# Will this change to a Trainium2 kernel pass its check?

The kernel runs 3 model parts in a row (nemotron, olmoe, olmo) on the 8 cores of one Trainium2 chip. It is written with Tile and Bass and kept as a source tree under src/, which a build step joins into one file. The check builds it, runs it in the instruction-level simulator with the race detector on, and compares the outputs with a reference. The source before the change passes.

## The change

~~~diff
--- a/src/nemotron/constants.py
+++ b/src/nemotron/constants.py
@@ -3,11 +3,10 @@
 from src.common.pipeline import ByHand
 from src.nemotron.config import FF_T, MASKED, ROT, T, TH, TQ
 def ones_under(L):
-    on, done = ByHand(L.tc, "ones", "first", "second"), {}
-    for tile, engine, signal in zip(L.x, (L.nc.vector, L.nc.gpsimd), (on.first, on.second)):
-        ones_pairs(engine, tile[TH : TH + 1].rearrange("p a f -> p (a f)")).then_inc(signal, 1)
-        done[signal, 1] = [tile]
-    return done
+    on = ByHand(L.tc, "ones", "written")
+    for tile in L.x:
+        ones_pairs(L.nc.vector, tile[TH : TH + 1].rearrange("p a f -> p (a f)")).then_inc(on.written, 1)
+    return {(on.written, 1 + b): [tile] for b, tile in enumerate(L.x)}
 def make_selectors(L):
     L.idc = L.attention.tile([TH + 1, 2, TH], BF16, "idc")
     for a in range(2):
--- a/src/nemotron/weights.py
+++ b/src/nemotron/weights.py
@@ -8,7 +8,7 @@
 def load_inputs(L):
     nc, ins, x_area, early = L.nc, L.ins, L.area("x"), L.area("early")
     L.b_row = early.tile([128, D // XB], BF16, "b_row")
-    clear(nc.vector, L.b_row[:])
+    clear(nc.gpsimd, L.b_row[:])
     L.x = [x_area.tile([TH + 1, 2, D // XB], BF16, f"x{b}") for b in range(XB)]
     x = ins["x"].rearrange("(a p) (b f) -> b p a f", p=TH, b=XB)
     loads = [Load(tile, x[b], into=tile[0:TH]) for b, tile in enumerate(L.x)]
--- a/src/schedule.py
+++ b/src/schedule.py
@@ -7,8 +7,8 @@
 from src.olmoe.plan import Olmoe
 def run(program):
     first, second, third = (layer(program, out) for layer, out in zip((Nemotron, Olmoe, Olmo), program.outs))
+    program.constants.build()
     nemotron.load_inputs(first)
-    program.constants.build()
     olmoe.read_rank(second)
     nemotron.start(first)
     nemotron.attend(first)
~~~

## Review

The diff moves the ones row of x1 from nc.gpsimd to nc.vector, where that of x0 already is, counts both on one semaphore, moves the b_row clear to nc.gpsimd, and builds program.constants before load_inputs. This look asks what src/nemotron/constants.py holds around ones_under.

~~~text
$ cat -n src/nemotron/constants.py | sed -n '1,70p'
1	from src.common.base import ALU, BF16, CORES, F32
2	from src.common.constants import causal, fold, ones_pairs, select
3	from src.common.pipeline import ByHand
4	from src.nemotron.config import FF_T, MASKED, ROT, T, TH, TQ
5	def ones_under(L):
6	    on, done = ByHand(L.tc, "ones", "first", "second"), {}
7	    for tile, engine, signal in zip(L.x, (L.nc.vector, L.nc.gpsimd), (on.first, on.second)):
8	        ones_pairs(engine, tile[TH : TH + 1].rearrange("p a f -> p (a f)")).then_inc(signal, 1)
9	        done[signal, 1] = [tile]
10	    return done
11	def make_selectors(L):
12	    L.idc = L.attention.tile([TH + 1, 2, TH], BF16, "idc")
13	    for a in range(2):
14	        L.nc.gpsimd.tensor_copy(L.idc[0:TH, a, :], L.ident[0:TH, 0:TH])
15	def make_constants(L):
16	    nc = L.nc
17	    L.gb = {k: (L.keep if k == "up" else L.attention).tile([128, 128], BF16, f"gb_{k}") for k in ("k", "q", "v", "up")}
18	    L.cols = L.keep.tile([128, 2, 128], BF16, "cols")
19	    L.diag = L.attention.tile([128, 2, TH], BF16, "diag")
20	    for t in (L.gb["k"], L.cols, L.diag, L.gb["q"]):
21	        nc.gpsimd.memset(t[:], 0.0)
22	    L.mask = L.attention.tile([128, 2, TH], BF16, "mask")
23	    causal(nc, L.mask[:], MASKED)
24	    L.rot = L.attention.tile([128, 128], BF16, "rot")
25	    L.neg_rot = L.attention.tile([128, 128], BF16, "neg_rot")
26	    for t, hi, lo in ((L.rot, -1.0, 1.0), (L.neg_rot, 1.0, -1.0)):
27	        nc.gpsimd.memset(t[:], 0.0)
28	        for rows, fill, base in ((slice(0, 32), hi, ROT), (slice(32, 64), lo, 0)):
29	            select(nc, t[rows, :], t[rows, :], [[-1, 128]], ALU.not_equal, 1, base, fill)
30	def make_late_constants(L):
31	    nc = L.nc
32	    L.v = L.attention.tile([128, 2, 128], BF16, "v")
33	    nc.gpsimd.memset(L.v[:], 0.0)
34	    nc.gpsimd.memset(L.gb["v"][:], 0.0)
35	    L.unit_cols = L.mid.tile([128, 2, 128], BF16, "unit_cols")
36	    nc.gpsimd.memset(L.unit_cols[:], 0.0)
37	    nc.gpsimd.memset(L.unit_cols[:, 0, 0:1], 1.0)
38	    nc.gpsimd.memset(L.unit_cols[:, 1, 1:2], 1.0)
39	    nc.gpsimd.memset(L.gb["up"][:], 0.0)
40	def make_selections(L):
41	    L.pick = L.keep.tile([128, FF_T], F32, "pick")
42	    fold(L.nc, L.pick[:], L.ident[:, 0 : 2 * FF_T], "p (k q) -> p k q", q=2)
43	    L.odd_even = L.keep.tile([2 * CORES, 2], BF16, "odd_even")
44	    fold(L.nc, L.odd_even[:], L.ident[0 : 2 * CORES, 0 : 2 * CORES], "p (k q) -> p q k", q=2)
45	def double_trig(L):
46	    nc = L.nc
47	    nc.gpsimd.tensor_copy(L.trig2[:], L.trig[:].unsqueeze(2).to_broadcast([2 * TQ, T // TQ, 2, ROT]))
48	    L.rope_base = L.attention.tile([128, 2, T], BF16, "rope_base")
49	    nc.gpsimd.memset(L.rope_base[64:128, 0, :], 1.0)
50	    nc.gpsimd.memset(L.rope_base[64:128, 1, :], 0.0)
~~~

Those lines show ones_under with two counters on two engines before the change, each listed at 1. This look asks how src/nemotron/weights.py uses the returned dictionary and orders the x loads and b_row.

~~~text
$ cat -n src/nemotron/weights.py | sed -n '1,70p'
1	from src.common.base import BF16, CORES
2	from src.common.constants import LN_EXP, clear
3	from src.common.stream import Load, Loads
4	from src.nemotron.config import CHUNK, D, DOWN_LOADS, HEADS, KT, NO, ROT, T, TH, TQ, XB, XC
5	from src.nemotron.constants import ones_under
6	def by_partition(w):
7	    return w.rearrange("(b p c) f -> p b c f", b=XB, p=128)
8	def load_inputs(L):
9	    nc, ins, x_area, early = L.nc, L.ins, L.area("x"), L.area("early")
10	    L.b_row = early.tile([128, D // XB], BF16, "b_row")
11	    clear(nc.vector, L.b_row[:])
12	    L.x = [x_area.tile([TH + 1, 2, D // XB], BF16, f"x{b}") for b in range(XB)]
13	    x = ins["x"].rearrange("(a p) (b f) -> b p a f", p=TH, b=XB)
14	    loads = [Load(tile, x[b], into=tile[0:TH]) for b, tile in enumerate(L.x)]
15	    L.stream.issue("nemotron_x", loads, beside=lambda: ones_under(L))
16	    L.trig = early.tile([2 * TQ, T // TQ, ROT], BF16, "trig")
17	    L.trig2 = early.tile([2 * TQ, T // TQ, 2, ROT], BF16, "trig2")
18	    L.junk = early.tile([TH, 1024], BF16, "junk")
19	    L.g1 = L.attention.tile([128, KT], BF16, "g1")
20	    g_a, b_a = ins["g_a"][:].rearrange("(b p c) -> p b c", b=XB, p=128), ins["b_a"][:].rearrange("(b f) -> b f", b=XB)
21	    angles = [ins[name].rearrange("(q s) f -> q s f", q=TQ) for name in ("cos", "sin")]
22	    L.stream.aside(
23	        [Load(L.g1, g_a, into=L.g1[:].rearrange("p (b c) -> p b c", b=XB)), Load(L.b_row, b_a, into=L.b_row[0:XB])]
24	        + [Load(L.trig, src, into=L.trig[i * TQ : (i + 1) * TQ]) for i, src in enumerate(angles)]
25	    )
26	    nc.scalar.preload_act_table_set(LN_EXP)
27	def second_norm(L):
28	    L.gb2_rows = rows = L.mid.tile([KT, 2, 128], BF16, "gb2_rows")
29	    source = {name: L.ins[name][:].rearrange("(k p) -> k p", p=128) for name in ("g_m", "b_m")}
30	    return [Load(rows, source[name], into=rows[:, i, :]) for i, name in enumerate(("g_m", "b_m"))]
31	def k_q_v(L):
32	    kv, q, loads = L.area("kv"), L.area("q"), Loads()
33	    w_k, w_q, w_v = (by_partition(L.ins[name]) for name in ("w_k", "w_q", "w_v"))
34	    cuts = [divmod(4 * k, XC) for k in range(KT // 4)]
35	    L.w_k = [loads.take(kv, f"w_k{b}", w_k[:, b]) for b in range(XB)]
36	    L.w_q = [loads.take(q, f"w_q{k}", w_q[:, b, c : c + 4]) for k, (b, c) in enumerate(cuts)]
37	    L.w_v = [loads.take(kv, f"w_v{b}", w_v[:, b]) for b in range(XB)]
38	    return loads
39	def out_proj(L):
40	    area, w_o, loads = L.area("o"), L.ins["w_o"].rearrange("(r h p) f -> h p r f", r=CORES, h=HEADS), Loads()
41	    L.w_o = [loads.take(area, f"w_o{h}", w_o[h]) for h in range(HEADS)]
42	    return loads
43	def up_proj(L, *cuts):
44	    w_up, loads = L.ins["w_up"].rearrange("(r n p) f -> n p r f", r=CORES, n=NO), Loads()
45	    for n, lo, hi in cuts:
46	        tile = loads.take(L.up, f"w_up{n}_{lo}", w_up[n][:, lo:hi])
47	        L.w_up |= {(n, r): tile[:, r - lo] for r in range(lo, hi)}
48	    return loads
49	def down_proj(L):
50	    area, w_down, loads = L.area("down"), L.ins["w_down"].rearrange("(i p) f -> p i f", p=128), Loads()
51	    L.w_down = {}
52	    for cuts, (q0, q1) in DOWN_LOADS:
53	        for lo, hi in zip(cuts, cuts[1:]):
54	            tile = loads.take(area, f"w_down{q0}_{lo}", w_down[:, lo:hi, q0 * CHUNK : q1 * CHUNK])
55	            for i in range(lo, hi):
56	                L.w_down |= {(i, q): tile[:, i - lo, (q - q0) * CHUNK : (q - q0 + 1) * CHUNK] for q in range(q0, q1)}
57	    return loads
~~~

The lines of src/nemotron/constants.py import causal, fold, ones_pairs and select from src.common.constants. This look asks what ones_pairs emits, and what program.constants.build may emit if defined there.

~~~text
$ cat -n src/common/constants.py | sed -n '1,80p'
1	from concourse import mybir
2	from src.common.arena import TOP, Span
3	from src.common.base import ALU, AX, BF16, CORES, F32
4	from src.common.routes import STEP
5	LN_EXP = "natural_log_exp_and_others"
6	SILU = "silu_and_others"
7	def select(nc, out, in_, pattern, op, mult, base=0, fill=0.0):
8	    nc.gpsimd.affine_select(
9	        out=out, in_=in_, pattern=pattern, compare_op=op, fill=fill, base=base, channel_multiplier=mult
10	    )
11	def diagonal(nc, out, value=1.0):
12	    nc.gpsimd.memset(out, 0.0)
13	    select(nc, out, out, [[-1, out.shape[1]]], ALU.not_equal, 1, fill=value)
14	def causal(nc, out, masked):
15	    nc.gpsimd.memset(out, 0.0)
16	    steps = [[0, n] for n in out.shape[1:-1]] + [[-1, out.shape[-1]]]
17	    select(nc, out, out, steps, ALU.is_ge, 1, fill=masked)
18	def fold(nc, out, ident, pattern, **sizes):
19	    with nc.allow_low_precision(reason="0/1 entries"):
20	        nc.vector.tensor_reduce(out=out, in_=ident.rearrange(pattern, **sizes), axis=AX.X, op=ALU.add)
21	def clear(engine, out):
22	    engine.memset(out.bitcast(F32), 0.0)
23	def ones_pairs(engine, out):
24	    return engine.memset(out.bitcast(mybir.dt.uint32), 0x3F803F80)
25	OWN = 16
26	SPAN = Span(TOP - 2784, 2784)
27	class Constants:
28	    def __init__(self, nc, area):
29	        self.nc = nc
30	        self.ones = area.tile([128, 128], BF16, "ones")
31	        self.zeros = area.tile([128, 512], BF16, "zeros")
32	        self.ident = area.tile([128, 128], BF16, "ident")
33	        self.ident_f = area.tile([128, 128], F32, "ident_f")
34	        self.ones_f = area.tile([128, 128], F32, "ones_f")
35	        self.squares = self.ident, self.ident_f, self.ones, self.ones_f
36	        self.rowsel = area.tile([128, OWN, STEP], BF16, "rowsel")
37	    def build(self):
38	        self.nc.vector.memset(self.ones[:], 1.0)
39	        clear(self.nc.vector, self.zeros[:])
40	        diagonal(self.nc, self.ident[:])
41	    def build_rows(self):
42	        self.nc.gpsimd.memset(self.rowsel[:], 0.0)
43	        fold(self.nc, self.rowsel[:, :, 0], self.ident[:], "p (r a) -> p a r", r=CORES)
44	    def build_float(self):
45	        self.nc.gpsimd.memset(self.ones_f[:], 1.0)
46	        diagonal(self.nc, self.ident_f[:])
~~~

Those lines showed build's memsets and affine_select touching tiles made in the constructor, and ones_pairs as one memset of the slice that it is given. This look asks how issue, beside and aside in src/common/stream.py use the dictionary of ones_under.

~~~text
$ cat -n src/common/stream.py | sed -n '1,80p'
1	from collections import Counter
2	from typing import NamedTuple
3	from src.common.base import BF16
4	from src.common.order import wait_for
5	LANES = 10
6	class Load(NamedTuple):
7	    tile: object
8	    src: object
9	    into: object = None
10	    piece: int | None = None
11	SHORT = 4096
12	class Loads(list):
13	    def take(self, area, name, src, piece=None):
14	        tile = area.tile([*src.shape], BF16, name)
15	        self.append(Load(tile, src, piece=piece))
16	        return tile
17	    def matrix(self, area, name, weights, n, piece=None):
18	        return self.take(area, name, weights.rearrange("(p k) c -> p k c", k=n), piece)
19	def short(loads):
20	    return [one._replace(piece=SHORT) for one in loads]
21	class Stream:
22	    def __init__(self, tc):
23	        self.tc, self.issued = tc, 0
24	        self.lanes = [tc.alloc_semaphore(f"lane{k}") for k in range(LANES)]
25	        self.latest = {}
26	    def aside(self, loads):
27	        for one in loads:
28	            self.tc.nc.scalar.dma_start(out=one.tile[:] if one.into is None else one.into, in_=one.src)
29	    def issue(self, name, loads, after=(), beside=dict):
30	        sync, done, count = self.tc.nc.sync, {}, Counter()
31	        with self.tc.tile_critical(name=f"load_{name}", done=done) as section:
32	            done |= beside()
33	            for entry in loads:
34	                together = entry if isinstance(entry, list) else [entry]
35	                lane = self.lanes[self.issued % LANES]
36	                self.issued += 1
37	                if count[lane]:
38	                    sync.wait_ge(lane, count[lane])
39	                for one in together:
40	                    into = one.tile[:] if one.into is None else one.into
41	                    cut = {} if one.piece is None else {"max_dma_last_dim": one.piece}
42	                    sync.dma_start(out=into, in_=one.src, **cut).then_inc(lane, 16)
43	                count[lane] += 16 * len(together)
44	                landed = {one.tile[:].tensor.name: one.tile for one in together}
45	                done[lane, count[lane]] = self.latest[lane] = [*landed.values()]
46	        wait_for(self.tc, section, after, "DMA engines reserved for the exchange")
~~~

Both versions of ones_under go through L.x, which has XB tiles. This look asks what XB is and who reads L.x in src/nemotron.

~~~text
$ grep -rnE 'XB\b|L\.x\b|b_row|first\.x\b' src
src/nemotron/norm1.py:7:from src.nemotron.config import C_COLS, D, EPS, FF_T, KT, N_DVE, ON_ACT, ROT, T, TH, TQ, XB, XC
src/nemotron/norm1.py:10:    row = L.b_row[:].rearrange("b (p c) -> b c p", c=XC)
src/nemotron/norm1.py:11:    places = [ps[:, c * XB : (c + 1) * XB] for c in range(XC)]
src/nemotron/norm1.py:12:    side_by_side(L.nc, places, [(row[:, c, :], L.ident[:, 0:XB]) for c in range(XC)])
src/nemotron/norm1.py:14:        out=L.u[:, :, 193].rearrange("p (b c) -> p b c", b=XB), in_=ps[:, 0:KT].rearrange("p (c b) -> p b c", b=XB)
src/nemotron/norm1.py:21:    nc.vector.reduce_sum(out=c_sum[:], in_=L.x[0][0:TH, :, 0:C_COLS], axis=AX.X)
src/nemotron/norm1.py:37:    view = [x[:].rearrange("t a (p c) -> t a c p", c=XC) for x in L.x]
src/nemotron/norm1.py:65:            src, total, bias = L.x[1][0:TH, a, D // XB - n_act :], L.ac[:, i, a : a + 1], L.neg_c[:, a : a + 1]
src/nemotron/norm1.py:72:            nc.vector.bn_stats(out=L.st[:, a, c, :], in_=L.x[c // 3][0:TH, a, c % 3 * 512 : (c % 3 + 1) * 512])
src/nemotron/config.py:16:XB = 2
src/nemotron/config.py:17:XC = KT // XB
src/nemotron/constants.py:7:    for tile, engine, signal in zip(L.x, (L.nc.vector, L.nc.gpsimd), (on.first, on.second)):
src/nemotron/weights.py:4:from src.nemotron.config import CHUNK, D, DOWN_LOADS, HEADS, KT, NO, ROT, T, TH, TQ, XB, XC
src/nemotron/weights.py:7:    return w.rearrange("(b p c) f -> p b c f", b=XB, p=128)
src/nemotron/weights.py:10:    L.b_row = early.tile([128, D // XB], BF16, "b_row")
src/nemotron/weights.py:11:    clear(nc.vector, L.b_row[:])
src/nemotron/weights.py:12:    L.x = [x_area.tile([TH + 1, 2, D // XB], BF16, f"x{b}") for b in range(XB)]
src/nemotron/weights.py:13:    x = ins["x"].rearrange("(a p) (b f) -> b p a f", p=TH, b=XB)
src/nemotron/weights.py:14:    loads = [Load(tile, x[b], into=tile[0:TH]) for b, tile in enumerate(L.x)]
src/nemotron/weights.py:20:    g_a, b_a = ins["g_a"][:].rearrange("(b p c) -> p b c", b=XB, p=128), ins["b_a"][:].rearrange("(b f) -> b f", b=XB)
src/nemotron/weights.py:23:        [Load(L.g1, g_a, into=L.g1[:].rearrange("p (b c) -> p b c", b=XB)), Load(L.b_row, b_a, into=L.b_row[0:XB])]
src/nemotron/weights.py:35:    L.w_k = [loads.take(kv, f"w_k{b}", w_k[:, b]) for b in range(XB)]
src/nemotron/weights.py:37:    L.w_v = [loads.take(kv, f"w_v{b}", w_v[:, b]) for b in range(XB)]
src/nemotron/oproj.py:10:    columns = lambda me: L.x[me // 4][0:TH, :, 384 * (me % 4) : 384 * (me % 4 + 1)]
~~~

The earlier lines left open where layer areas lie and what L.area("early") and "x" share with. This look asks which lines in src place areas and spans named x or early.

~~~text
$ grep -rnE 'early|"x"|Span\(|SPAN|Constants\(|def area|alloc_semaphore|ByHand\(' src
src/main.py:2:from src.common.constants import SPAN
src/main.py:12:    SPAN,
src/main.py:13:    nemotron=(nemotron_plan.SPANS, nemotron_plan.BANKS),
src/main.py:14:    olmoe=(olmoe_plan.SPANS, olmoe_plan.BANKS),
src/main.py:15:    olmo=(olmo_plan.SPANS, olmo_plan.BANKS),
src/nemotron/config.py:28:WARM = {"x": 80, "c": 6, "halves": 5, "heads": 4, "last_head": 10, "w_o": 26, "up": 44}
src/nemotron/schedule.py:10:    L.keep_warm("x")
src/nemotron/constants.py:6:    on, done = ByHand(L.tc, "ones", "first", "second"), {}
src/nemotron/plan.py:4:SPANS = {
src/nemotron/plan.py:5:    "x": Span(0, 12288),
src/nemotron/plan.py:6:    "u": Span(12288, 9984),
src/nemotron/plan.py:7:    "kv": Span(22272, 12288),
src/nemotron/plan.py:8:    "q": Span(34560, 18432),
src/nemotron/plan.py:9:    "o": Span(52992, 18432),
src/nemotron/plan.py:10:    "up": Span(71424, 55296),
src/nemotron/plan.py:11:    "early": Span(163584, 6656),
src/nemotron/plan.py:12:    "heads": Span(170240, 8544),
src/nemotron/plan.py:13:    "down": Span(126720, 55296, ("early", "heads")),
src/nemotron/plan.py:14:    "keep": Span(182016, 1472),
src/nemotron/plan.py:15:    "mid": Span(183488, 7264),
src/nemotron/plan.py:16:    "attention": Span(190752, 10816),
src/nemotron/plan.py:17:    "mix": Span(0, 9216, ("x",)),
src/nemotron/plan.py:18:    "x2": Span(12288, 9216, ("u",)),
src/nemotron/plan.py:19:    "h2": Span(22272, 9984, ("kv",)),
src/nemotron/plan.py:20:    "rows2": Span(34560, 3456, ("q",)),
src/nemotron/plan.py:21:    "hidden": Span(38016, 12192, ("q",)),
src/nemotron/plan.py:22:    "sums": Span(52992, 18432, ("o",)),
src/nemotron/plan.py:23:    "results": Span(0, 4160, ("mix",)),
src/nemotron/plan.py:24:    "late": Span(177920, 4096, ("down",)),
src/nemotron/plan.py:25:    "more_late": Span(206464, 1024),
src/nemotron/weights.py:9:    nc, ins, x_area, early = L.nc, L.ins, L.area("x"), L.area("early")
src/nemotron/weights.py:10:    L.b_row = early.tile([128, D // XB], BF16, "b_row")
src/nemotron/weights.py:13:    x = ins["x"].rearrange("(a p) (b f) -> b p a f", p=TH, b=XB)
src/nemotron/weights.py:16:    L.trig = early.tile([2 * TQ, T // TQ, ROT], BF16, "trig")
src/nemotron/weights.py:17:    L.trig2 = early.tile([2 * TQ, T // TQ, 2, ROT], BF16, "trig2")
src/nemotron/weights.py:18:    L.junk = early.tile([TH, 1024], BF16, "junk")
src/nemotron/ffn.py:13:    early, late = order[:-LATE_UP], order[-LATE_UP:]
src/nemotron/ffn.py:18:    for j, (n, r) in enumerate(early):
src/nemotron/qkv.py:26:    yield "early"
src/common/layer.py:11:        self.constants = Constants(tc.nc, arena.area("constants"))
(113 lines in all)
~~~

The stream lines showed issue naming its section and no engine list. This look asks which docs lines describe tile_critical and done.

~~~text
$ grep -rnE 'tile_critical|done=' docs
(library or docs, not printed)
~~~

The grep pointed to docs/trainium-docs/programming-models/02-tile.md lines 118 to 160 for done. This look asks what those say about two keys of one semaphore and about increments in order.

~~~text
$ cat -n docs/trainium-docs/programming-models/02-tile.md | sed -n '112,172p'
(library or docs, not printed)
~~~

The grep for L.x and b_row named src/nemotron/norm1.py as a reader of both; src/nemotron/oproj.py line 10 takes L.x too. This look asks which instructions there read row TH of x and rows of b_row, and on which engines.

~~~text
$ cat -n src/nemotron/norm1.py | sed -n '1,80p'
1	from src.common.activations import scale_rows
2	from src.common.base import ACT, ALU, AX, BF16, F32, over_last, over_middle
3	from src.common.matmul import side_by_side
4	from src.common.norms import Moments, sum_squares
5	from src.common.pipeline import move_scaled
6	from src.common.rows import to_all_partitions
7	from src.nemotron.config import C_COLS, D, EPS, FF_T, KT, N_DVE, ON_ACT, ROT, T, TH, TQ, XB, XC
8	def bias1(L):
9	    ps = L.bank("b_a")
10	    row = L.b_row[:].rearrange("b (p c) -> b c p", c=XC)
11	    places = [ps[:, c * XB : (c + 1) * XB] for c in range(XC)]
12	    side_by_side(L.nc, places, [(row[:, c, :], L.ident[:, 0:XB]) for c in range(XC)])
13	    L.nc.scalar.copy(
14	        out=L.u[:, :, 193].rearrange("p (b c) -> p b c", b=XB), in_=ps[:, 0:KT].rearrange("p (c b) -> p b c", b=XB)
15	    )
16	def center_rows(L):
17	    nc = L.nc
18	    c_sum = L.attention.tile([TH, 2], F32, "c_sum")
19	    c16 = L.attention.tile([TH, 2], BF16, "c16")
20	    L.neg_c = L.keep.tile([TH, 2], F32, "neg_c")
21	    nc.vector.reduce_sum(out=c_sum[:], in_=L.x[0][0:TH, :, 0:C_COLS], axis=AX.X)
22	    nc.vector.tensor_scalar(out=c16[:], in0=c_sum[:], scalar1=1.0 / C_COLS, scalar2=None, op0=ALU.mult)
23	    nc.vector.tensor_scalar(out=L.neg_c[:], in0=c16[:], scalar1=-1.0, scalar2=None, op0=ALU.mult)
24	    cr = L.bank("c_row")
25	    places = [cr[TH : TH + 1, a * TH : (a + 1) * TH] for a in range(2)]
26	    side_by_side(nc, places, [(c16[:, a : a + 1], L.ident[0:TH, 0:TH]) for a in range(2)])
27	    nc.vector.tensor_scalar(
28	        out=L.idc[TH : TH + 1].rearrange("p a t -> p (a t)"), in0=cr[TH : TH + 1, 0:T],
29	        scalar1=-1.0, scalar2=None, op0=ALU.mult,
30	    )
31	def norm1_transposed(L):
32	    nc = L.nc
33	    L.u = L.area("u").tile([128, KT, 208], BF16, "u")
34	    L.g1f = L.attention.tile([128, KT], F32, "g1f")
35	    nc.scalar.copy(out=L.g1f[:], in_=L.g1[:])
36	    nc.gpsimd.tensor_copy(L.u[:, :, 192], L.g1[:])
37	    view = [x[:].rearrange("t a (p c) -> t a c p", c=XC) for x in L.x]
38	    for j0 in range(0, KT, 2):
39	        pair = j0 // 2
40	        ps = L.bank("xt", pair % 7)
41	        tiles = [(j0 + i // 2, i % 2) for i in range(4)]
42	        side_by_side(
43	            nc, [ps[:, i * TH : (i + 1) * TH] for i in range(4)],
44	            [(view[j // XC][:, a, j % XC, :], L.idc[:, a, :]) for j, a in tiles],
45	        )
46	        if pair in ON_ACT:
47	            for j in (j0, j0 + 1):
48	                nc.scalar.activation(
49	                    out=L.u[:, j, 0:T], in_=ps[:, (j - j0) * T : (j - j0 + 1) * T], func=ACT.Copy,
50	                    scale=L.g1f[:, j : j + 1],
51	                )
52	        else:
53	            tokens = ps[:, 0 : 2 * T].rearrange("p (j t) -> p j t", j=2)
54	            move_scaled(nc, L.u[:, j0 : j0 + 2, 0:T], tokens, L.g1f[:, j0 : j0 + 2])
55	        if pair == KT // 4 - 1:
56	            bias1(L)
57	            L.keep_warm("halves")
58	def stats(L):
59	    nc = L.nc
60	    L.st = L.attention.tile([TH, 2, N_DVE, 6], F32, "st")
61	    L.ac = L.attention.tile([TH, 2, 2], F32, "ac")
62	    n_act = D - N_DVE * 512
63	    for i in range(2):
64	        for a in range(2):
65	            src, total, bias = L.x[1][0:TH, a, D // XB - n_act :], L.ac[:, i, a : a + 1], L.neg_c[:, a : a + 1]
66	            if i:
67	                sum_squares(nc, L.junk[:, 0:n_act], src, total, bias=bias)
68	            else:
69	                nc.scalar.activation(out=L.junk[:, 0:n_act], in_=src, func=ACT.Identity, bias=bias, accum_out=total)
70	    for c in range(N_DVE):
71	        for a in range(2):
72	            nc.vector.bn_stats(out=L.st[:, a, c, :], in_=L.x[c // 3][0:TH, a, c % 3 * 512 : (c % 3 + 1) * 512])
73	def norm1_stats(L):
74	    nc, ac = L.nc, L.ac
75	    n_dve = float(N_DVE * 512)
76	    mv = L.attention.tile([TH, 2, 2], F32, "mv")
77	    for a in range(2):
78	        nc.vector.bn_aggr(out=mv[:, a, :], in_=L.st[:, a])
79	    d, total, squares = (L.attention.tile([TH, 2], F32, f"st1_{k}") for k in ("d", "total", "squares"))
80	    nc.vector.tensor_tensor(out=d[:], in0=mv[:, :, 0], in1=L.neg_c[:], op=ALU.add)
~~~

The grep for areas and spans placed Constants at src/common/layer.py line 11. This look asks what the program and layer do on the engines before load_inputs.

~~~text
$ cat -n src/common/layer.py | sed -n '1,80p'
1	from src.common.base import F32
2	from src.common.constants import Constants
3	from src.common.exchange import Exchange
4	from src.common.matmul import Warm
5	from src.common.stream import Stream
6	class Program:
7	    def __init__(self, tc, ins, outs, arena):
8	        self.tc, self.nc, self.arena = tc, tc.nc, arena
9	        self.ins, self.outs = ins, outs
10	        self.stream, self.exchange = Stream(tc), Exchange(tc)
11	        self.constants = Constants(tc.nc, arena.area("constants"))
12	        self.warm = Warm(tc.nc, self.constants)
13	class Layer:
14	    name = None
15	    areas = ()
16	    rings = ()
17	    idle = "idle"
18	    idle_matmuls, idle_columns = {}, 512
19	    def __init__(self, program, out):
20	        self.tc, self.nc, self.arena = program.tc, program.nc, program.arena
21	        self.stream, self.exchange, self.warm = program.stream, program.exchange, program.warm
22	        self.constants = program.constants
23	        self.ident, self.ident_f, self.ones, self.ones_f = self.constants.squares
24	        prefix = self.name + "_"
25	        self.ins = {k.removeprefix(prefix): v for k, v in program.ins.items() if k.startswith(prefix)}
26	        self.out = out
27	        for span in self.areas:
28	            setattr(self, span, self.area(span))
29	        for ring in self.rings:
30	            setattr(self, ring, self.arena.ring(f"{self.name}.{ring}"))
31	    def area(self, span):
32	        return self.arena.area(f"{self.name}.{span}")
33	    def bank(self, name, k=None, dtype=F32, shape=None):
34	        return self.arena.bank(f"{self.name}.{name}", k, dtype, shape)
35	    def keep_warm(self, name, behind=None):
36	        own = f"idle_{name}"
37	        at = own if f"{self.name}.{own}" in self.arena.plan.banks else self.idle
38	        if self.idle_matmuls[name]:
39	            ps = getattr(self, at).tile([128, 512], F32, "warm") if at in self.rings else self.bank(at)
40	            self.warm(self.idle_matmuls[name], ps, self.idle_columns, behind)
41	def input_shards(**layers):
42	    return {f"{layer}_{name}": axes for layer, shards in layers.items() for name, axes in shards.items()}
~~~

The lines of 02-tile.md say that Tile puts no waits between the instructions of a body, even on a single engine. This look asks what docs say of completion order of DVE instructions and of increments on one semaphore.

~~~text
$ grep -rnE '(complete|completes|finish|finishes|retire|retires|increment|increments)[^.]{0,60} (in order|out of order|in program order)|in-order|overtake|pipelin.*(DVE|Vector|engine)|same semaphore' docs/trainium-docs
(library or docs, not printed)
~~~

Program makes Exchange(tc) before load_inputs, and its content is still open. This look asks whether that constructor in src/common/exchange.py emits engine work before the gpsimd clear.

~~~text
$ cat -n src/common/exchange.py | sed -n '1,60p'
1	from contextlib import ExitStack, contextmanager
2	from typing import Callable, NamedTuple
3	import concourse.bass as bass
4	from src.common.base import CORES, EVERYONE
5	from src.common.matmul import product
6	from src.common.order import no_wait_for
7	from src.common.routes import ALL_ENGINES, PORTS, address, arms, engines, port_rows, row_plan
8	TO_SLOTS = "R p f -> S p R f"
9	STACKED = {2: "R p f -> S (R p) f", 3: "R p a f -> S (R p) a f"}
10	SLICES = "R p S f -> S p R f"
11	ROW_SLICES = "R (S a) f -> S (R a) f"
12	class Piece(NamedTuple):
13	    place: Callable
14	    mine: object
15	    whole: list
16	    senders: tuple = tuple(range(1, CORES))
17	class Box:
18	    def __init__(self, name, shape, dtype, outbox, inbox, stacked=False):
19	        rows, *rest = shape
20	        self.mine = outbox.tile(shape, dtype, f"{name}_mine")
21	        whole = [CORES * rows, *rest] if stacked else [rows, CORES, *rest]
22	        self.every = inbox.tile(whole, dtype, f"{name}_every")
23	        self.pattern = STACKED[len(shape)] if stacked else TO_SLOTS
24	class Share:
25	    def __init__(self, box, k, width):
26	        self.box, self.first, self.width, self.every = box, k * width, width, box.every
27	        self.mine = box.mine[:, self.first : self.first + width]
28	    def of(self, r):
29	        return self.every[:, r, self.first : self.first + self.width]
30	def shares(name, groups, rows, width, dtype, outbox, inbox):
31	    boxes = [Box(f"{name}{k}", [rows, n * width], dtype, outbox, inbox) for k, n in enumerate(groups)]
32	    return boxes, [Share(box, k, width) for box, n in zip(boxes, groups) for k in range(n)]
33	class Exchange:
34	    def __init__(self, tc):
35	        self.tc = tc
36	        self.cc, self.slots = None, []
37	        self.sends = {}
38	    def open(self, slots, outs, barrier=None):
39	        shared = [t[:] for t in outs]
40	        self.stack = ExitStack()
41	        self.cc = self.stack.enter_context(
42	            self.tc.collective(replica_groups=EVERYONE, shared_outs=shared, sems=slots, stream=barrier)
43	        )
44	        self.slots = list(self.cc.sems)
45	    def close(self):
46	        assert not self.slots, f"{len(self.slots)} slots too many"
47	        self.stack.close()
48	    @contextmanager
49	    def block(self, *args, **kwargs):
50	        self.open(*args, **kwargs)
51	        yield self
52	        self.close()
53	    def slot(self):
54	        return self.slots.pop(0)
55	    def _broadcast(self, dst, src, slot, **pattern):
56	        inc = self.cc.remote_dma_broadcast_einops(dst, src, remote_sem=slot, **pattern)
57	        self.sends.setdefault(dst.tensor.name, []).append(self.cc.last_trigger)
58	        return inc
59	    def share(self, box):
60	        self.gather((box.every[:], box.mine[:]), pattern=box.pattern)
~~~

Those lines showed that Exchange's constructor emits no engine instruction. The question is what the check prints for the changed kernel.

## Verdict

1. The change moves the x1 ones memset to the vector engine, where that of x0 already was, and one semaphore lists x0 at 1 and x1 at 2; it clears b_row on gpsimd and builds the constants first.
2. Count: config.py line 16 gives XB = 2, so the body adds two increments and the largest listed value is 2. 02-tile.md line 168 asks that each tile be finished at its listed value, that the body add exactly the largest value on every path, and that no other code use the semaphore. Formerly each tile had its own semaphore, at 1. Both increments now come from one engine, whose queue 02-psum.md line 210 calls FIFO, so value 1 likely means the x0 memset. The detector's rule for this is open, but the risk is weighed as low.
3. Memory: x loads fill rows 0 to TH - 1 (weights.py line 14), the memsets row TH (src/nemotron/constants.py line 8), so they are disjoint. Constants.build (src/common/constants.py lines 37 to 40) allocates nothing, and load_inputs keeps its order of tiles, so no offsets move.
4. b_row: its clear and the aside DMA are ordinary Tile code, on one tile. Tile likely makes the scalar DMA wait for gpsimd instead of vector; bias1 then reads all rows.
5. Cycle: written ahead of the gpsimd clear stands the diagonal of build, which waits for no load; Exchange's constructor (lines 34 to 37) emits nothing. No cycle was found.
6. The mix writes over x were not followed to the end. The heaviest risk is the shared count, which likely holds.

Forecast: passes.

## The check

~~~text
tile_stack_nemotron_olmoe_olmo_b.py: 50 modules, 2797 lines
Relative error of output 0 in the simulator: 6.171e-03
Relative error of output 1 in the simulator: 7.142e-03
Relative error of output 2 in the simulator: 8.684e-03
1 passed
~~~

## What the pass rests on

The check passed; the rule on two increments of one semaphore stayed open. This look asks what the docs say of SemaphoreRace and of increments from two engines on one semaphore.

~~~text
$ grep -rnE 'SemaphoreRace|semaphore race|[Tt]wo engines .{0,60}(semaphore|increment)|increments? (of|from|by) (different|two|several)' docs
(nothing)
~~~

In norm1.py line 44 pairs x with idc for one product, and line 28 writes row TH of idc on the vector engine. This look asks how the changed src/nemotron/constants.py stands.

~~~text
$ cat -n src/nemotron/constants.py | sed -n '1,14p'
1	from src.common.base import ALU, BF16, CORES, F32
2	from src.common.constants import causal, fold, ones_pairs, select
3	from src.common.pipeline import ByHand
4	from src.nemotron.config import FF_T, MASKED, ROT, T, TH, TQ
5	def ones_under(L):
6	    on = ByHand(L.tc, "ones", "written")
7	    for tile in L.x:
8	        ones_pairs(L.nc.vector, tile[TH : TH + 1].rearrange("p a f -> p (a f)")).then_inc(on.written, 1)
9	    return {(on.written, 1 + b): [tile] for b, tile in enumerate(L.x)}
10	def make_selectors(L):
11	    L.idc = L.attention.tile([TH + 1, 2, TH], BF16, "idc")
12	    for a in range(2):
13	        L.nc.gpsimd.tensor_copy(L.idc[0:TH, a, :], L.ident[0:TH, 0:TH])
14	def make_constants(L):
~~~

Those lines showed both increments on L.nc.vector and the listed values 1 for x0 and 2 for x1; the docs grep found nothing on semaphore races. The question is whether the check still passes when two engines feed that one count.

The values 1 and 2 of the one semaphore in ones_under mean x0 and then x1 while both memsets stand on one engine queue in that order. With the x0 memset on gpsimd and the x1 memset on vector, the sum stays 2, so the build should accept it, but value 1 can come from either engine. A wait for value 1, which Tile likely places ahead of the first later access to x0, can then pass on the x1 increment, and the race detector likely reports a semaphore race.

~~~diff
--- a/src/nemotron/constants.py
+++ b/src/nemotron/constants.py
@@ -5,7 +5,8 @@
 def ones_under(L):
     on = ByHand(L.tc, "ones", "written")
     for tile in L.x:
-        ones_pairs(L.nc.vector, tile[TH : TH + 1].rearrange("p a f -> p (a f)")).then_inc(on.written, 1)
+        engine = L.nc.gpsimd if tile is L.x[0] else L.nc.vector
+        ones_pairs(engine, tile[TH : TH + 1].rearrange("p a f -> p (a f)")).then_inc(on.written, 1)
     return {(on.written, 1 + b): [tile] for b, tile in enumerate(L.x)}
 def make_selectors(L):
     L.idc = L.attention.tile([TH + 1, 2, TH], BF16, "idc")
~~~

The build likely succeeds and the run likely stops with SemaphoreRace on the semaphore ones_written, because the wait for value 1 can be met by the increment of gpsimd or of vector.

~~~text
tile_stack_nemotron_olmoe_olmo_b.py: 50 modules, 2798 lines
E   concourse.bass_interp.WorkerFailure: Worker process crashed during simulation: 1 (exit code 1), 2 (exit code 1), 3 (exit code 1), 4 (exit code 1), 5 (exit code 1), 6 (exit code 1), 7 (exit code 1), 8 (exit code 1)
E   Worker 1 raised RuntimeError: Attempt to read data for sbuf tensor x0_116 (id: 13) accessed memory that's partially uninitialized [len(self.mem_ids) = 408]
E   caused by RuntimeError: in instruction I-6995: OpDebugInfo(OpDebugInfoData { op_name: None, tensorizer_id: None, filename: Some("tile_stack_nemotron_olmoe_olmo_b.py"), lineno: Some(199), bass_funcname: Some("common_matmul__product"), kernel_name: Some("test_tile_stack_nemotron_olmoe_olmo_b:timed_kernel"), 
E   (The other workers' errors are in this exception's `raised`, and on stderr.)
1 failed
~~~

## Why

The changed kernel passed with both ones memsets of ones_under (src/nemotron/constants.py) on the vector engine, x0 first, and one semaphore listing x0 at 1 and x1 at 2. The try moved the x0 memset alone to gpsimd and kept those values; the run then failed on a partially uninitialized read of x0 in common_matmul__product. That fits value 1 being reached by the x1 increment before row TH of x0 was written, but the message names no wait. The runs do not isolate the b_row clear or the earlier build call.

The try failed as forecast, but not by SemaphoreRace: the printed error was a RuntimeError about uninitialized data.

In these versions ones_under held with one engine behind each semaphore, and failed with two engines behind one semaphore whose values 1 and 2 stood for x0 and x1.

Read before the verdict: src/nemotron/constants.py:1-70, src/nemotron/weights.py:1-70, src/common/constants.py:1-80, src/common/stream.py:1-80, docs/trainium-docs/programming-models/02-tile.md:112-172, src/nemotron/norm1.py:1-80, src/common/layer.py:1-80, src/common/exchange.py:1-60.
